# Will this change to a Trainium2 kernel pass its check?

The kernel runs 4 model parts in a row (aimv2, gmlpb, mamba370, rnnt) on the 8 cores of one Trainium2 chip. It is written with Tile and Bass and kept as a source tree under src/, which a build step joins into one file. The check builds it, runs it in the instruction-level simulator with the race detector on, and compares the outputs with a reference. The source before the change passes.

## The change

~~~diff
--- a/src/aimv2/attention.py
+++ b/src/aimv2/attention.py
@@ -69,7 +69,6 @@
         permute(k, range(4))
         k.dve.hold(nc.gpsimd, norm.freed[TILES - 1])
         own = own_rows(k, own_lane)
-        k.pool.hold(nc.gpsimd, k.pool(nc.gpsimd.memset(k["h0"][:], 0.0)))
         rows = vectors.load(k, vector_lane)
         attend.weights(0, 0, lambda j: scores.step(1, 1))
         for b in range(3):
--- a/src/common/consts.py
+++ b/src/common/consts.py
@@ -1,11 +1,10 @@
 from src.common.arena import CONST
-from src.common.dims import ALU, BF16, F32, SEQ, STEPS
+from src.common.dims import ALU, BF16, F32
 PLAN = {
     "ident": (CONST, [128, 128], BF16),
     "ones": (CONST + 256, [128, 128], BF16),
     "causal": (CONST + 512, [128, 128], BF16),
     "identf": (CONST + 768, [128, 128], F32),
-    "sel": (CONST + 1280, [128, STEPS, 32], BF16),
     "eps": (CONST + 2944, [128, 1], F32),
     "fold": (CONST + 2976, [128, 128], F32),
     "fold4": (CONST + 4672, [128, 128], F32),
@@ -43,9 +42,4 @@
     _diagonals(k, "fold4", 0.25, 32)
     _causal(k, "causal")
     _causal(k, "causalf")
-    t, g = k["sel"], k.nc.gpsimd
-    k.pool.hold(g, k.pool(g.memset(t[:], 0.0)))
-    for base in (0, -64):
-        k.pool.hold(g, k.pool(g.affine_select(out=t[:, :, 0:SEQ], in_=t[:, :, 0:SEQ], compare_op=ALU.not_equal, fill=1.0, base=base,
-                                              pattern=[[-SEQ, STEPS], [-1, SEQ]], channel_multiplier=1)))
 
--- a/src/common/vectors.py
+++ b/src/common/vectors.py
@@ -1,18 +1,18 @@
 import concourse.bass as bass
 from src.common.arena import CONST
-from src.common.dims import BF16, F32
+from src.common.dims import BF16, F32, SEQ
 from src.common.pe import flip, flip_out
-FIRST = {"gmlpb_g_a0": 0, "gmlpb_b_a0": 4, "mamba370_g_a": 8, "mamba370_g_o": 16, "taps": 32, "rnnt_g_m": 48, "rnnt_b_m": 52, "rnnt_b_mup": 56}
-ROWS = 72
+FIRST = {"gmlpb_g_a0": 0, "gmlpb_b_a0": 4, "mamba370_g_a": 8, "mamba370_g_o": 16, "taps": 32, "rnnt_g_m": 48, "rnnt_b_m": 52, "rnnt_b_mup": 56, "rnnt_b_in": 72}
+ROWS = 84
 PLAN = {
     "rows": (CONST + 3488, [ROWS, 128], BF16),
-    "cols": (CONST + 3744, [128, ROWS], F32),
+    "cols": (CONST + 1280, [128, ROWS], F32),
     "urows": (CONST + 4032, [16, 96], BF16),
     "ucols": (CONST + 4224, [96, 16], F32),
     "skip": (CONST + 4288, [128, 2], BF16),
     "hdt": (CONST + 4320, [128, 2, 4], BF16),
     "hf": (CONST + 4352, [128, 4], F32),
-    "h0": (CONST + 4384, [128, 128], BF16),
+    "h0": (CONST + 1664, [SEQ, 512], BF16),
     "ghalf": (CONST + 4640, [128, 4], F32),
 }
 def column(k, name, n):
@@ -34,8 +34,7 @@
         lane.dma(start(out=out, in_=ins["mamba370_skip"][h:h + 1].partition_broadcast(64), allow_slow_non_contiguous=True))
     for i, n in enumerate(("dt_bias", "a_log")):
         lane.dma(start(out=k["hdt"][:, i, :], in_=ins[f"mamba370_{n}"].partition_broadcast(128)))
-    for g in range(4):
-        lane.dma(start(out=k["h0"][32 * g:32 * g + 6, :], in_=ins["rnnt_h0"][:, 128 * g:128 * g + 128]))
+    lane.dma(start(out=k["h0"][:], in_=ins["rnnt_h0"]))
     return lane.n
 def turn(k, banks):
     view, c = flip(k, banks[0], k["rows"], ROWS, 1)
--- a/src/mamba370/sequence.py
+++ b/src/mamba370/sequence.py
@@ -65,7 +65,7 @@
         mix.join(3)
         mix.product(3, vd)
         end = mix.finish(1, nc.vector, k.dve)
-        finished(k, ["rrow", "bo", "bmd"], (k.io[0], rows))
+        finished(k, ["bo", "bmd"], (k.io[0], rows))
         finished(k, "send5_0", (k.pool, first))
         finished(k, "send5_1", (k.dve, end))
         first_out(k, 1, k.bank[7])
--- a/src/rnnt/drive.py
+++ b/src/rnnt/drive.py
@@ -1,30 +1,22 @@
-from src.common.dims import A
+from src.common.dims import A, ALU
 from src.common.pe import flip, flip_out, mm
+from src.common.vectors import column
+GATES = (("r", 0, 3), ("n", 2, 5), ("z", 1, 7))
 def drive(k, ready):
-    nc, pe, act, dve = k.nc, k.pe, k.act, k.dve
-    xT, out = k["rxT"], k["drive"]
+    nc, pe, dve, xT = k.nc, k.pe, k.dve, k["rxT"]
     dve.hold(nc.tensor, ready)
-    view, c = flip(k, k.bank[7], k["y2"][0:A, 0:512], A, 4)
+    view, c = flip(k, k.bank[2], k["y2"][0:A, 0:512], A, 4)
     dve.hold(nc.tensor, flip_out(k, xT[:], view, c))
     k.stream.ready(nc.tensor, "rin0", "rin1")
-    for bank, at in ((2, 0), (3, 1)):
-        gates = ((0, 0), (2, 64)) if at == 0 else ((1, 0),)
-        for kt in range(5):
-            for gate, row in gates:
-                ps = k.bank[bank][row:row + A, :]
-                if kt < 4:
-                    last = mm(k, ps, xT[:, kt, :], k[f"rin{kt // 2}"][:, kt % 2, gate, :], kt == 0)
-                else:
-                    last = mm(k, ps, k["ones"][0:1, 0:A], k["rrow"][:, 512 * gate:512 * gate + 512], False, True)
-        c = pe(last)
-        pe.hold(nc.scalar, c)
-        if at == 0:
-            act(nc.scalar.copy(out[0:A, 0, :], k.bank[2][0:A, :]))
-            pe.hold(nc.vector, c)
-            dve(nc.vector.tensor_copy(out[64:64 + A, 0, :], k.bank[2][64:64 + A, :]))
-        else:
-            act(nc.scalar.copy(out[0:A, 1, :], k.bank[3][0:A, :]))
+    bias, done = column(k, "rnnt_b_in", 12), {}
+    for name, gate, bank in GATES:
+        out = k.bank[bank][:, 0:4 * A].rearrange("p (t a) -> p t a", t=4)
+        for t in range(4):
+            for kt in range(4):
+                last = mm(k, out[:, t], k[f"rin{kt // 2}"][:, kt % 2, gate, 128 * t:128 * t + 128], xT[:, kt, :], kt == 0, kt == 3)
+        pe.hold(nc.vector, pe(last))
+        done[name] = dve(nc.vector.tensor_tensor(k[f"drive_{name}"][:], out, bias[:, 4 * gate:4 * gate + 4].unsqueeze(2).to_broadcast([128, 4, A]), ALU.add))
     for h in range(2):
-        k.stream.release(f"rin{h}", pe, c)
-    return [(dve, dve.n), (act, act.n)]
+        k.stream.release(f"rin{h}", pe, pe.n)
+    return done
 
--- a/src/rnnt/last.py
+++ b/src/rnnt/last.py
@@ -1,10 +1,10 @@
 from src.aimv2.down import rest_out
 from src.common.dims import LN_EXP, SIGMOID
-from src.common.pe import Feed, warm
+from src.common.pe import Feed
 from src.common.section import behind, finished, section
 from src.mamba370 import own
+from src.rnnt import loop
 from src.rnnt.drive import drive
-from src.rnnt.loop import loop
 from src.rnnt.mlp import mlp, residual, statistics
 def last(k):
     nc = k.nc
@@ -12,32 +12,32 @@
         nc.scalar.preload_act_table_set(LN_EXP)
         gained, squared = own.gains_out(k)
         k.dve.hold(nc.gpsimd, gained[1])
-        nc.gpsimd.memset(k["trC"][:], 0.0)
-        padded = k.pool(nc.gpsimd.memset(k["hT2"][:], 0.0))
+        padded = k.pool(nc.gpsimd.memset(k["trC"][:], 0.0))
+        state = loop.first(k, k.bank[5])
         first = Feed(own.w_out(k, 0, gained, lambda: k.act.hold(nc.vector, scale), k.bank[2]))
         first.take(8)
         scale = own.sums(k, squared[1], k.bank[1])
         nc.scalar.preload_act_table_set(SIGMOID)
         first.drain()
         ready = k.dve.n
-        ready = drive(k, ready)
+        loop.early(k, state)
+        driven = drive(k, ready)
         k.pool.hold(nc.vector, padded)
         k.stream.issue("rup0")
         k.stream.issue("rdn0")
         half = []
-        rest = Feed(own.w_out(k, 1, gained, lambda: None, k.bank[1]))
-        def between(i, place):
-            if i == 6 and place:
+        rest = Feed(own.w_out(k, 1, gained, lambda: None, k.bank[3]))
+        def between(i):
+            if i == 7:
                 half.append(residual(k, 0, k.dve.n))
-            elif rest.take() < 1:
+            elif not rest.take(2):
                 k.stream.issue("rdn1")
-                warm(k, k.bank[3], 1)
         def after(i):
-            if i == 7:
+            if i == 8:
                 statistics(k, 0, half[0])
-            if i == 0:
+            if i == 1:
                 rest_out(k, k.bank[0])
-        end = loop(k, ready, between, after)
+        end = loop.loop(k, driven, between, after)
         nc.scalar.preload_act_table_set(LN_EXP)
         end = mlp(k, end)
         finished(k, "y3", (k.dve, end))
--- a/src/rnnt/loads.py
+++ b/src/rnnt/loads.py
@@ -17,7 +17,6 @@
 DENSE += [(f"rdn{h}", [128, 8, 512], _plain("rnnt_w_mdown", 0, 512, 1024 * h, 1024 * h + 1024)) for h in range(2)]
 def biases(k, lane):
     start = k.nc.sync.dma_start
-    lane.dma(start(out=k["rrow"][:], in_=k.ins["rnnt_b_in"].unsqueeze(0)))
     for t, name in (("bo", "rnnt_b_o"), ("bmd", "rnnt_b_mdown")):
         for j in range(4):
             lane.dma(start(out=k[t][32 * j:32 * j + 32, :], in_=k.ins[name][128 * j:128 * j + 128].partition_broadcast(32)))
--- a/src/rnnt/loop.py
+++ b/src/rnnt/loop.py
@@ -1,77 +1,71 @@
-from src.common.dims import A, ACT, ALU, SEQ, STEPS
-from src.common.pe import mm
-R, N, Z, TURN = 4, 5, 2, 6
+from src.common.dims import ACT, ALU, SEQ, STEPS
+from src.common.pe import flip, mm
+R, N, Z = 4, 1, 6
 BACK = ((R, 1), (N, 0), (Z, 2))
-DRIVE = {R: (0, 0, 0), N: (64, 0, 128), Z: (0, 1, 0)}
-def turn(k, slot, *terms):
-    nc, pe, dve = k.nc, k.pe, k.dve
-    six = k["ident"][:].rearrange("p (g b) -> p g b", g=4)[:, :, 0:SEQ]
-    out = k.bank[TURN][:, 0:4 * SEQ].rearrange("p (g b) -> p g b", g=4)
-    for i, (term, ready) in enumerate(terms):
-        dve.hold(nc.tensor, ready)
-        last = mm(k, out, term, six, i == 0, i == len(terms) - 1)
-    pe.hold(nc.vector, pe(last))
-    c = dve(nc.vector.tensor_copy(k["hT2"][:, slot % 2, :, 0:SEQ], out))
-    if slot:
-        dve(nc.vector.tensor_copy(k["trC"][:, :, SEQ * (slot - 1):SEQ * slot], out))
-    return c
-def drive_part(k, i, bank, lane, c):
-    row, gate, lo = DRIVE[bank]
-    lane.hold(k.nc.tensor, c)
-    for g in range(4):
-        mm(k, k.bank[bank][32 * g:32 * g + 32, lo:lo + 128], k["sel"][row:row + A, i, :], k["drive"][row:row + A, gate, 128 * g:128 * g + 128], True)
-def loop(k, ready, between, after):
+def _sums(bank):
+    return bank[:, 0:4 * SEQ].rearrange("p (t b) -> p t b", t=4)
+def _slot(t, i):
+    return t[:, :, SEQ * i:SEQ * i + SEQ]
+def _back(k, bank, gate, state, fresh):
+    out = _sums(k.bank[bank])
+    for t in range(4):
+        for kt in range(4):
+            last = mm(k, out[:, t], k[f"rback{kt // 2}"][:, kt % 2, gate, 128 * t:128 * t + 128], state[:, kt, :], fresh and kt == 0, kt == 3)
+    return k.pe(last)
+def _drive(k, bank, name, i, start=True):
+    return mm(k, _sums(k.bank[bank]), k["ident"][:], _slot(k[f"drive_{name}"], i), start)
+def first(k, bank):
+    nc, dve = k.nc, k.dve
+    view, c = flip(k, bank, k["h0"][:], SEQ, 4)
+    k.pe.hold(nc.vector, c)
+    dve(nc.vector.tensor_copy(k["h0T"][:], view))
+    return dve(nc.vector.tensor_copy(k["state0"][:], view))
+def early(k, ready):
+    k.dve.hold(k.nc.tensor, ready)
+    k.stream.ready(k.nc.tensor, "rback0", "rback1")
+    return {bank: _back(k, bank, gate, k["h0T"], True) for bank, gate in BACK if bank != N}
+def loop(k, driven, between, after):
     nc, pe, act, dve = k.nc, k.pe, k.act, k.dve
-    state = [k["state0"], k["state1"]]
-    rg, zg, ng, rn, rn2, zh, omz, nt, zhb, ntb = (k[n] for n in ("rg", "zg", "ng", "rn", "rn2", "zh", "omz", "nt", "zhb", "ntb"))
-    first = dve(nc.vector.tensor_copy(state[0][:], k["h0"][:]))
-    flipped = turn(k, 0, (k["h0"][:], first))
-    for lane, c in ready:
-        lane.hold(nc.tensor, c)
-    k.stream.ready(nc.tensor, "rback0", "rback1")
-    for bank in (R, N, Z):
-        drive_part(k, 0, bank, dve, 0)
+    rg, zg, ng, rn, rn2, gap, part = (k[n] for n in ("rg", "zg", "ng", "rn", "rn2", "gap", "part"))
+    read, moved = {}, 0
     for i in range(STEPS):
-        old, new = state[i % 2], state[1 - i % 2]
-        dve.hold(nc.tensor, flipped)
+        old, new = k[f"state{i % 2}"], k[f"state{1 - i % 2}"]
+        state = _slot(k["trC"], i - 1) if i else k["h0T"]
         done = {}
         for bank, gate in BACK:
-            for kt in range(4):
-                for g in range(4):
-                    w = k[f"rback{kt // 2}"][:, kt % 2, gate, 128 * g:128 * g + 128]
-                    last = mm(k, k.bank[bank][32 * g:32 * g + 32, 0:128], k["hT2"][:, i % 2, kt, :], w, False, kt == 3)
-            done[bank] = pe(last)
+            name = {R: "r", Z: "z"}.get(bank)
+            if name and i:
+                act.hold(nc.tensor, read[bank])
+                _drive(k, bank, name, i)
+            dve.hold(nc.tensor, moved)
+            if name and not i:
+                dve.hold(nc.tensor, driven[name])
+                done[bank] = pe(_drive(k, bank, name, 0, False))
+            else:
+                done[bank] = _back(k, bank, gate, state, not name)
         pe.hold(nc.scalar, done[R])
-        r_read = act(nc.scalar.activation(rg[:], k.bank[R][:, 0:128], ACT.Sigmoid))
+        read[R] = act(nc.scalar.activation(rg[:], _sums(k.bank[R]), ACT.Sigmoid))
+        act.hold(nc.vector, read[R])
+        pe.hold(nc.vector, done[N])
+        dve(nc.vector.tensor_tensor(rn[:], rg[:], _sums(k.bank[N]), ALU.mult))
+        dve.hold(nc.vector)
+        c = dve(nc.vector.tensor_tensor(rn2[:], rn[:], _slot(k["drive_n"], i), ALU.add))
+        dve.hold(nc.scalar, c)
+        c = act(nc.scalar.activation(ng[:], rn2[:], ACT.Tanh))
         pe.hold(nc.scalar, done[Z])
-        z_ready = act(nc.scalar.activation(zg[:], k.bank[Z][:, 0:128], ACT.Sigmoid))
-        z_read = act(nc.scalar.activation(omz[:], k.bank[Z][:, 0:128], ACT.Sigmoid, scale=-1.0))
-        act.hold(nc.vector, r_read)
-        pe.hold(nc.vector, done[N])
-        dve(nc.vector.tensor_tensor(rn[:], rg[:], k.bank[N][:, 0:128], ALU.mult))
+        read[Z] = act(nc.scalar.activation(zg[:], _sums(k.bank[Z]), ACT.Sigmoid))
+        act.hold(nc.vector, c)
+        dve(nc.vector.tensor_tensor(gap[:], old[:], ng[:], ALU.subtract))
+        act.hold(nc.vector, read[Z])
         dve.hold(nc.vector)
-        n_read = dve(nc.vector.tensor_tensor(rn2[:], rn[:], k.bank[N][:, 128:256], ALU.add))
-        dve.hold(nc.scalar, n_read)
-        act(nc.scalar.activation(ng[:], rn2[:], ACT.Tanh))
-        act.hold(nc.vector, z_ready)
-        kept = dve(nc.vector.tensor_tensor(zhb[:], zg[:], old[:], ALU.mult))
-        dve(nc.vector.tensor_tensor(zh[:], zg[:], old[:], ALU.mult))
-        act.hold(nc.vector)
-        added = dve(nc.vector.tensor_tensor(ntb[:], ng[:], omz[:], ALU.mult))
-        dve(nc.vector.tensor_tensor(nt[:], ng[:], omz[:], ALU.mult))
+        dve(nc.vector.tensor_tensor(part[:], zg[:], gap[:], ALU.mult))
+        dve.hold(nc.vector)
+        moved = dve(nc.vector.tensor_tensor(_slot(k["trC"], i), ng[:], part[:], ALU.add))
         if i + 1 < STEPS:
-            drive_part(k, i + 1, R, act, r_read)
-        between(i, 0)
-        if i + 1 < STEPS:
-            drive_part(k, i + 1, N, dve, n_read)
-            drive_part(k, i + 1, Z, act, z_read)
-        between(i, 1)
-        flipped = turn(k, i + 1, (zhb[:], kept), (ntb[:], added))
-        if i + 1 < STEPS:
-            dve.hold(nc.vector, added + 1)
-            dve(nc.vector.tensor_tensor(new[:], nt[:], zh[:], ALU.add))
+            dve(nc.vector.tensor_tensor(new[:], ng[:], part[:], ALU.add))
+        between(i)
         after(i)
     for h in range(2):
         k.stream.release(f"rback{h}", pe, pe.n)
-    return dve.n
+    return moved
 
--- a/src/rnnt/plan.py
+++ b/src/rnnt/plan.py
@@ -1,17 +1,13 @@
 from src.common.arena import EXTRA
 from src.common.arena import WORK as W
-from src.common.dims import A, BF16, F32
-from src.rnnt.config import DIM, GATES
+from src.common.dims import A, BF16, F32, SEQ
 PLAN = {
-    "rrow": (EXTRA + 1024, [1, GATES], BF16),
     "rxT": (W + 41760, [128, 4, A], BF16),
-    "drive": (W + 42272, [128, 2, DIM], BF16),
-    "hT2": (W + 45344, [128, 2, 4, 32], BF16),
-    "zhb": (W + 45856, [128, 128], BF16),
-    "ntb": (W + 46112, [128, 128], BF16),
-    "state0": (W + 48160, [128, 128], F32),
-    "state1": (W + 48672, [128, 128], F32),
-    **{n: (W + 49440 + 512 * i, [128, 128], F32) for i, n in enumerate(("rg", "zg", "ng", "rn", "rn2", "zh", "omz", "nt"))},
+    "drive_r": (W + 42272, [128, 4, A], BF16),
+    "drive_z": (W + 42752, [128, 4, A], BF16),
+    "drive_n": (W + 43232, [128, 4, A], F32),
+    "h0T": (W + 44192, [128, 4, SEQ], BF16),
+    **{n: (W + 44256 + 96 * i, [128, 4, SEQ], F32) for i, n in enumerate(("state0", "state1", "rg", "zg", "ng", "rn", "rn2", "gap", "part"))},
     "trC": (W + 53536, [128, 4, 64], BF16),
     "bo": (EXTRA + 4096, [128, 128], BF16),
     "bmd": (EXTRA + 4352, [128, 128], BF16),
~~~

## Review

Nothing has been printed yet except the change itself, which moves cols and h0 in CONST, drops sel and rewrites the RNN-T loop. Which files make up src/, and how are they named?

~~~text
$ wc -l src/*
     1 src/NAME
    68 src/aimv2/attend.py
    91 src/aimv2/attention.py
    10 src/aimv2/config.py
    69 src/aimv2/dense.py
    28 src/aimv2/down.py
    43 src/aimv2/gate_up.py
    30 src/aimv2/loads.py
    54 src/aimv2/norm.py
    45 src/aimv2/plan.py
    57 src/aimv2/project.py
    38 src/aimv2/qkv.py
    38 src/aimv2/scores.py
   206 src/build.py
    19 src/common/arena.py
    50 src/common/consts.py
    10 src/common/dims.py
    22 src/common/exchange.py
    36 src/common/kit.py
    29 src/common/lanes.py
    15 src/common/norms.py
    30 src/common/outputs.py
    40 src/common/pe.py
    27 src/common/section.py
    44 src/common/stream.py
    44 src/common/vectors.py
     2 src/gmlpb/config.py
    72 src/gmlpb/dense_in.py
    30 src/gmlpb/dense_out.py
    34 src/gmlpb/loads.py
    25 src/gmlpb/plan.py
    29 src/gmlpb/position.py
    30 src/gmlpb/spatial.py
    26 src/main.py
     3 src/mamba370/config.py
    33 src/mamba370/link.py
    12 src/mamba370/loads.py
    58 src/mamba370/mix.py
    50 src/mamba370/own.py
    41 src/mamba370/plan.py
    49 src/mamba370/project.py
    73 src/mamba370/sequence.py
    47 src/mamba370/steps.py
    24 src/mamba370/weights.py
     1 src/rnnt/config.py
    29 src/rnnt/drive.py
    44 src/rnnt/last.py
    24 src/rnnt/loads.py
    76 src/rnnt/loop.py
    98 src/rnnt/mlp.py
    25 src/rnnt/plan.py
    47 src/schedule.py
  2126 total
~~~

The new code calls flip, flip_out, mm and Feed, which no printed line has shown. What do they write in common/pe.py, in which dtype and shape, and what does Feed.take return?

~~~text
$ cat -n src/common/pe.py | sed -n '1,40p'
1	from src.common.dims import ALU, BF16
2	def mm(k, out, lhsT, rhs, start, stop=False):
3	    return k.nc.tensor.matmul(out, lhsT, rhs, start=start, stop=stop, skip_group_check=True)
4	def flip(k, bank, src, n, tiles, width=128):
5	    step = 1024 // tiles
6	    ps = bank[:].bitcast(BF16).rearrange("p (t n) -> p t n", n=step)
7	    for t in range(tiles):
8	        last = k.nc.tensor.transpose(ps[0:width, t, 0:n], src[:, width * t:width * t + width], k["ident"][0:n, 0:n])
9	    return ps[0:width, :, 0:n], k.pe(last)
10	def flip_out(k, out, view, count, cols=None):
11	    k.pe.hold(k.nc.vector, count)
12	    if cols is None:
13	        return k.dve(k.nc.vector.tensor_copy(out, view))
14	    tiles = view.shape[1]
15	    for t in range(tiles):
16	        c = k.dve(k.nc.vector.tensor_scalar(out[:, t, :], view[:, t, :], cols[:, t:t + 1], cols[:, tiles + t:tiles + t + 1], ALU.mult, ALU.add))
17	    return c
18	class Feed:
19	    def __init__(self, *pieces):
20	        self.queue = list(pieces)
21	    def add(self, *pieces):
22	        self.queue += pieces
23	    def take(self, n=1):
24	        for i in range(n):
25	            while self.queue:
26	                try:
27	                    next(self.queue[0])
28	                    break
29	                except StopIteration:
30	                    self.queue.pop(0)
31	            else:
32	                return i
33	        return n
34	    def drain(self):
35	        while self.take():
36	            pass
37	def warm(k, bank, n, columns=512):
38	    for _ in range(n):
39	        last = k.nc.tensor.matmul(bank[:, 0:columns], k["ones"][:], k["ones"][:, 0:1].to_broadcast([128, columns]), start=True, stop=True)
40	    return k.pe(last)
~~~

The change alters finished() arguments in mamba370/sequence.py and, in last.py, the condition on which rdn1 is issued. How do the ready, release and issue calls in common/stream.py order the loads?

~~~text
$ cat -n src/common/stream.py | sed -n '1,44p'
1	from src.common.arena import RING, SLOT, SLOTS
2	from src.common.lanes import Lane
3	from src.common.section import finished
4	class Stream:
5	    def __init__(self, k, loads, slots):
6	        self.k, self.loads, self.next = k, loads, 0
7	        self.lane = [Lane(k.tc, f"slot{s}") for s in range(SLOTS)]
8	        self.slot = {load[0]: s for load, s in zip(loads, slots, strict=True)}
9	        self.holder, self.freed = {}, set()
10	        self.credit, self.arrival = {}, {}
11	        k.lanes += self.lane
12	        k.loose |= set(self.lane)
13	    def restart(self):
14	        self.credit, self.arrival = {}, {}
15	    def take(self, engine):
16	        name, shape, _ = self.loads[self.next]
17	        s = self.slot[name]
18	        old = self.holder.get(s)
19	        assert old is None or old in self.freed, f"{name} would overwrite {old}, which is still in use"
20	        for lane, count in self.credit.pop(s, ()):
21	            lane.hold(engine, count)
22	        self.holder[s] = name
23	        self.next += 1
24	        return self.k.place(name, RING + SLOT * s, shape)
25	    def issue(self, upto):
26	        k = self.k
27	        while upto not in self.holder.values() or self.holder[self.slot[upto]] != upto:
28	            name, _, parts = self.loads[self.next]
29	            t, lane = self.take(k.nc.sync), self.lane[self.slot[name]]
30	            for where, src in parts(k):
31	                lane.dma(k.nc.sync.dma_start(out=t[where], in_=src))
32	            self.arrival[name] = lane.n
33	            finished(k, name, (lane, lane.n))
34	    def ready(self, engine, *names):
35	        for name in names:
36	            if name in self.arrival:
37	                self.lane[self.slot[name]].hold(engine, self.arrival[name])
38	    def release(self, name, lane, count, last=True):
39	        s = self.slot[name]
40	        arrived = [(self.lane[s], self.arrival[name])] if name in self.arrival else []
41	        finished(self.k, name, *arrived, (lane, count))
42	        if last:
43	            self.credit[s] = ((lane, count),)
44	            self.freed.add(name)
~~~

The order of sections and loads is unread. In which order does schedule.py place the sections and loads?

~~~text
$ cat -n src/schedule.py | sed -n '1,47p'
1	from src.aimv2 import loads as aimv2_loads
2	from src.aimv2.attention import attention
3	from src.aimv2.dense import dense
4	from src.common import exchange, outputs
5	from src.common.dims import AB, ABC
6	from src.gmlpb import loads as gmlpb_loads
7	from src.gmlpb.dense_out import dense_out
8	from src.gmlpb.spatial import spatial
9	from src.mamba370 import loads as mamba_loads
10	from src.mamba370.sequence import sequence
11	from src.rnnt.last import last
12	from src.rnnt import loads as rnnt_loads
13	LOADS = [*gmlpb_loads.POSITION, *aimv2_loads.FIRST, *mamba_loads.W_IN, *aimv2_loads.DOWN[0], *gmlpb_loads.W_IN, *gmlpb_loads.W_OUT,
14	         *aimv2_loads.DOWN[1], *mamba_loads.W_OUT[0], *rnnt_loads.GATES, *mamba_loads.W_OUT[1], *rnnt_loads.DENSE]
15	SLOT = [*range(14), 1,
16	        0, 2, 3,
17	        4, 5, 6,
18	        7, 8, 9, 10, 11,
19	        12, 13, 1,
20	        0, 2,
21	        7, 8, 9, 10,
22	        11, 3,
23	        7, 8, 0, 2, 11]
24	def run(k):
25	    outs = k.outs
26	    attention(k)
27	    turn = "R e S t -> S e R t"
28	    exchange.send(k, (k["recv1a"][:], k["send1a"][:], turn), (k["recv1b"][:], k["send1b"][:], turn))
29	    dense(k)
30	    exchange.send(k, (k["recv2"][:], k["gvn"][:].rearrange("p (s f) -> p s f", s=8), "R t S f -> S t R f"))
31	    spatial(k)
32	    exchange.send(k, *[(k[f"recv3_{q}"][:], k[f"send3_{q}"][:], "R f S t -> S f R t") for q in range(2)])
33	    dense_out(k)
34	    exchange.send(k, (k["recv4"][:], k["send4"][:], "R p q l -> S p R q l"))
35	    sequence(k)
36	    exchange.send(k, *[(k[f"recv5_{f}"][:], k[f"send5_{f}"][:], "R p S l -> S p R l") for f in range(2)])
37	    last(k)
38	    arrived = k.nc.gpsimd.tensor_copy(k["ghalf"][0:1, 0:1], k["sq"][0:1, 0, 0, 0:1])
39	    with k.tc.issue_after(arrived.ins):
40	        y1, first = outputs.gather(k, ("y1_all", k["y1"][:]), ("y0_first", k["y0_0"][:]))
41	    y2, = outputs.gather(k, ("y2_all", k["y2"][:]))
42	    rest, = outputs.gather(k, ("y0_rest", k["y0_1"][:]))
43	    outputs.store(k, outs[1], y1, ABC)
44	    outputs.store(k, outs[0], first, ABC)
45	    outputs.store(k, outs[2], y2, AB)
46	    outputs.store_last(k, outs[0], rest)
47	    outputs.store_halves(k, outs[3], outputs.gather_halves(k, k["y3"]))
~~~

The change shows sel at CONST+1280 and next eps at CONST+2944, and pe.py lines 4-9 flip into a bank as BF16. Hazards: bytes W+42272 to W+45120 shared, bytes of the old sel shared, banks 1-7 overwritten early, start flags per slice with a later accumulate, stream issue of rdn1. Which other tiles lie in CONST?

~~~text
$ grep -rnE 'CONST \+|CONST,' src
src/aimv2/plan.py:2:from src.common.arena import CONST, EXTRA, RECV
src/aimv2/plan.py:25:    "mx": (CONST + 5216, [128, 10, 4], F32),
src/aimv2/plan.py:26:    "nm": (CONST + 5376, [128, 10], F32),
src/aimv2/plan.py:27:    "rinv": (CONST + 5440, [128, 12], F32),
src/common/consts.py:4:    "ident": (CONST, [128, 128], BF16),
src/common/consts.py:5:    "ones": (CONST + 256, [128, 128], BF16),
src/common/consts.py:6:    "causal": (CONST + 512, [128, 128], BF16),
src/common/consts.py:7:    "identf": (CONST + 768, [128, 128], F32),
src/common/consts.py:8:    "sel": (CONST + 1280, [128, STEPS, 32], BF16),
src/common/consts.py:9:    "eps": (CONST + 2944, [128, 1], F32),
src/common/consts.py:10:    "fold": (CONST + 2976, [128, 128], F32),
src/common/consts.py:11:    "fold4": (CONST + 4672, [128, 128], F32),
src/common/consts.py:12:    "scrap": (CONST + 5184, [128, 1], F32),
src/common/consts.py:13:    "causalf": (CONST + 5504, [128, 128], F32),
src/common/consts.py:14:    "onef": (CONST + 6016, [128, 1], F32),
src/common/consts.py:15:    "heads": (CONST + 6048, [12, 4], BF16),
src/common/vectors.py:8:    "rows": (CONST + 3488, [ROWS, 128], BF16),
src/common/vectors.py:9:    "cols": (CONST + 3744, [128, ROWS], F32),
src/common/vectors.py:10:    "urows": (CONST + 4032, [16, 96], BF16),
src/common/vectors.py:11:    "ucols": (CONST + 4224, [96, 16], F32),
src/common/vectors.py:12:    "skip": (CONST + 4288, [128, 2], BF16),
src/common/vectors.py:13:    "hdt": (CONST + 4320, [128, 2, 4], BF16),
src/common/vectors.py:14:    "hf": (CONST + 4352, [128, 4], F32),
src/common/vectors.py:15:    "h0": (CONST + 4384, [128, 128], BF16),
src/common/vectors.py:16:    "ghalf": (CONST + 4640, [128, 4], F32),
~~~

The new drive, h0T and state tiles lie from W+42272 on according to the change; who else lies there is unread. Which tiles does mamba370/plan.py place in WORK?

~~~text
$ cat -n src/mamba370/plan.py | sed -n '1,41p'
1	from src.common.arena import EXTRA, RECV
2	from src.common.arena import WORK as W
3	from src.common.dims import AB, BF16, CORES, F32
4	from src.mamba370.config import DIM, T
5	PLAN = {
6	    "dtap": (W + 41728, [128, 16, 128], BF16),
7	    "hn": (W + 16896, [AB, 512], BF16),
8	    "mjunk": (W + 17920, [AB, 512], BF16),
9	    "send4": (W + 18944, [128, 4, AB], BF16),
10	    "mstats": (W + 64896, [128, 8], F32),
11	    "recv4": (RECV + 8704, [128, CORES, 4, AB], BF16),
12	    "mhT": (W + 20448, [128, 4, T], BF16),
13	    "pre": (W + 24544, [128, 4, 516], BF16),
14	    "u": (W + 28672, [128, 4, T], BF16),
15	    "zs": (W + 9728, [128, 2, T], BF16),
16	    **{n: (EXTRA + 64 * i, [128, 4, 4], F32) for i, n in enumerate(("xb", "ab", "da", "runp"))},
17	    "parts": (EXTRA + 256, [128, 4, 12], BF16),
18	    "run3": (W + 47872, [12, T], BF16),
19	    "th0": (W + 49920, [128, T], BF16),
20	    "th1": (W + 50944, [128, T], BF16),
21	    "runc": (W + 51968, [128, 4, 4], F32),
22	    "dtc": (W + 52032, [128, 4, 4], F32),
23	    "vd": (W + 52096, [128, 4, 4, 64], BF16),
24	    "gtd": (W + 54144, [128, 4, 128], BF16),
25	    "gto": (W + 55168, [128, 768], BF16),
26	    "fdd0": (W + 56704, [128, 4, 128], BF16),
27	    "fdo0": (W + 57728, [128, 768], BF16),
28	    "fdo1": (W + 16896, [128, 768], BF16),
29	    "fdd1": (W + 18432, [128, 4, 128], BF16),
30	    "dg": (W + 59264, [128, 4, 128], F32),
31	    **{f"ltd{i}": (W + 61312 + 1024 * i, [128, 4, 128], BF16) for i in range(2)},
32	    **{f"lto{i}": (W + (63360 if i == 0 else 8192), [128, 768], BF16) for i in range(2)},
33	    "mix": (W + 6144, [128, T], F32),
34	    "send5_0": (EXTRA + 6144, [128, CORES, AB], BF16),
35	    "send5_1": (EXTRA + 7168, [128, CORES, AB], BF16),
36	    "recv5_0": (RECV + 12800, [128, CORES, AB], BF16),
37	    "recv5_1": (RECV + 13824, [128, CORES, AB], BF16),
38	    "mg": (W + 24576, [128, 2, CORES, AB], BF16),
39	    "sq": (W + 26624, [128, 2, CORES, AB], BF16),
40	    "y2": (W + 22528, [AB, DIM], BF16),
41	}
~~~

The Feed in last.py, on own.w_out into bank 3, now calls rest.take(2) at every step but step 7. How many pieces does w_out in mamba370/own.py yield, which tiles and banks does it touch, and on what does it wait?

~~~text
$ cat -n src/mamba370/own.py | sed -n '1,50p'
1	from src.common.dims import AB, ACT, ALU
2	from src.common.pe import flip, flip_out
3	from src.common.norms import rstd
4	from src.common.section import finished
5	from src.common.vectors import column
6	from src.mamba370.config import INNER
7	def norm_in(k, ready, bank):
8	    nc, dve, act, y, st = k.nc, k.dve, k.act, k["y1"], k["mstats"]
9	    dve.hold(nc.vector, ready)
10	    c = dve(nc.vector.scalar_tensor_tensor(k["mjunk"][:], y[0:AB, :], 1 / 512, y[0:AB, :], ALU.mult, ALU.mult, accum_out=st[0:AB, 0:1]))
11	    act.hold(nc.vector, rstd(k, st[0:AB, 1:2], st[0:AB, 0:1], [(dve, c)]))
12	    c = dve(nc.vector.tensor_scalar(k["hn"][:], y[0:AB, :], st[0:AB, 1:2], None, ALU.mult))
13	    dve.hold(nc.tensor, c)
14	    view, c = flip(k, bank, k["hn"][:], AB, 4)
15	    return flip_out(k, k["send4"][:], view, c)
16	def gains_out(k):
17	    nc, g = k.nc, column(k, "mamba370_g_o", 16).rearrange("p (c f) -> p f c", f=2)
18	    gained, squared = [], []
19	    for f in range(2):
20	        m = k[f"recv5_{f}"]
21	        gained.append(k.dve(nc.vector.tensor_tensor(k["mg"][:, f], m[:], g[:, f].unsqueeze(2).to_broadcast([128, 8, AB]), ALU.mult)))
22	        squared.append(k.act(nc.scalar.activation(k["sq"][:, f], m[:], ACT.Square)))
23	    return gained, squared
24	def sums(k, squared, bank):
25	    nc, pe, st = k.nc, k.pe, k["mstats"]
26	    k.act.hold(nc.tensor, squared)
27	    for q in range(16):
28	        last = nc.tensor.matmul(bank[0:AB, 0:1], k["sq"][:, q // 8, q % 8, :], k["ones"][:, 0:1], start=q == 0, stop=q == 15)
29	    c = pe(last)
30	    finished(k, "sq", (k.act, squared), (pe, c))
31	    pe.hold(nc.vector, c)
32	    c = k.dve(nc.vector.tensor_scalar(st[0:AB, 4:5], bank[0:AB, 0:1], 1 / INNER, None, ALU.mult))
33	    return rstd(k, st[0:AB, 5:6], st[0:AB, 4:5], [(k.dve, c)])
34	def w_out(k, n, gained, scale, bank):
35	    nc, pe = k.nc, k.pe
36	    for q in range(16):
37	        if q % 8 == 0:
38	            k.dve.hold(nc.tensor, gained[q // 8])
39	            k.stream.ready(nc.tensor, f"mwo{n}0", f"mwo{n}1")
40	        tile = 2 * (q % 8) + q // 8
41	        last = nc.tensor.matmul(bank[0:AB, :], k["mg"][:, q // 8, q % 8, :], k[f"mwo{n}{tile // 8}"][:, tile % 8, :], start=q == 0, stop=q == 15)
42	        if q == 15:
43	            c = pe(last)
44	            for h in range(2):
45	                k.stream.release(f"mwo{n}{h}", pe, c)
46	            pe.hold(nc.vector, c)
47	            scale()
48	            c = k.dve(nc.vector.scalar_tensor_tensor(k["y2"][:, 512 * n:512 * n + 512], bank[0:AB, :], k["mstats"][0:AB, 5:6], k["y1"][0:AB, :], ALU.mult, ALU.add))
49	            finished(k, "y2", (k.dve, c))
50	        yield
~~~

The changed loop lets several slices of one bank each begin with start and later adds the drive with start false at step 0. What do the docs say about the start flag of a matmul and what it clears in PSUM?

~~~text
$ grep -rnE 'start=|start flag|accumulat|zero region|pending' docs
(library or docs, not printed)
~~~

plan.py of mamba370 puts dtap at W+41728; own.py lines 36-50 show 16 pieces per w_out. The docs grep pointed to 02-psum.md line 13 and 06-advanced-details.md line 154 for the start flag. What does 02-psum.md say about has_written in the lines that name it?

~~~text
$ grep -rnE 'has_written|zero region|first_mm' docs/trainium-docs/memories/02-psum.md
(library or docs, not printed)
~~~

The tiles at W+42272 to W+45120 overlap dtap of mamba370/plan.py line 6 by address; dims, the other users of dtap and the gmlpb tiles in WORK are unread. Where are A, SEQ, STEPS and OWN set, and who names dtap, y1, cols or h0?

~~~text
$ grep -rnE 'SEQ.*=|\bA, |OWN =|"dtap"|"y1"|"h0"|"cols"|\(W \+ .*gmlpb|"sel"|"rrow"|rest_out' src
src/aimv2/down.py:26:def rest_out(k, bank):
src/aimv2/config.py:1:from src.common.dims import A, AB, B, C, D
src/aimv2/config.py:8:CLASSES = [(0, 0, 480, "send1a", 0, 8, 0, A), (0, 480, 32, "send1a", 0, 8, A, B), (1, 0, 256, "send1a", 0, 8, AB, C),
src/aimv2/attention.py:72:        k.pool.hold(nc.gpsimd, k.pool(nc.gpsimd.memset(k["h0"][:], 0.0)))
src/aimv2/loads.py:2:from src.common.dims import A, AB, ABC, B, C, D
src/aimv2/loads.py:14:DOWN = [[(f"down{n}{j}", [128, 8, 512], _down(n, j, cnt)) for j, cnt in enumerate((8, 8, 6))] for n in range(2)]
src/aimv2/loads.py:23:    lane.dma(nc.gpsimd.dma_start(out=abc[0:A, :], in_=x[0:480, :].rearrange("(i r) f -> i r f", i=10)[:, bass.ds(pid * 6, 6), :]))
src/aimv2/attend.py:3:from src.common.dims import A, ACT, BF16, CORES, STEPS
src/schedule.py:40:        y1, first = outputs.gather(k, ("y1_all", k["y1"][:]), ("y0_first", k["y0_0"][:]))
src/common/outputs.py:2:from src.common.dims import A, AB, ABC, BF16, CORES, D, SEQ
src/common/outputs.py:19:        start(out=_rows(out[0:480, :]), in_=g[:, 0:A, :].rearrange("c (i j) f -> c i (j f)", j=SEQ))
src/common/dims.py:6:STEPS, SEQ = 10, 6
src/common/dims.py:7:A, B, C, D = 60, 4, 32, 64
src/common/dims.py:8:AB, ABC, OWN = A + B, A + B + C, A + B + C + D
src/common/consts.py:8:    "sel": (CONST + 1280, [128, STEPS, 32], BF16),
src/common/consts.py:46:    t, g = k["sel"], k.nc.gpsimd
src/common/consts.py:49:        k.pool.hold(g, k.pool(g.affine_select(out=t[:, :, 0:SEQ], in_=t[:, :, 0:SEQ], compare_op=ALU.not_equal, fill=1.0, base=base,
src/common/consts.py:50:                                              pattern=[[-SEQ, STEPS], [-1, SEQ]], channel_multiplier=1)))
src/common/vectors.py:9:    "cols": (CONST + 3744, [128, ROWS], F32),
src/common/vectors.py:15:    "h0": (CONST + 4384, [128, 128], BF16),
src/common/vectors.py:19:    return k["cols"][:, FIRST[name]:FIRST[name] + n]
src/common/vectors.py:38:        lane.dma(start(out=k["h0"][32 * g:32 * g + 6, :], in_=ins["rnnt_h0"][:, 128 * g:128 * g + 128]))
src/common/vectors.py:42:    flip_out(k, k["cols"][:].unsqueeze(1), view, c)
src/gmlpb/plan.py:8:    "y1": (W + 15552, [ABC, DIM], BF16),
src/gmlpb/dense_out.py:9:        prod, y = k["prod"], k["y1"]
src/gmlpb/dense_out.py:26:        finished(k, "y1", (dve, c))
src/gmlpb/loads.py:1:from src.common.dims import A, AB, ABC, CORES, rows_a
src/gmlpb/loads.py:10:        for lo, n in ((A, 4), (AB, 32)):
src/gmlpb/position.py:1:from src.common.dims import A, AB, ABC, BF16
src/mamba370/mix.py:1:from src.common.dims import A, AB, ACT, ALU, CORES, STEPS
src/mamba370/project.py:1:from src.common.dims import A, AB, ACT, ALU, CORES, STEPS
src/mamba370/project.py:35:            last = nc.tensor.matmul(bank[:], k["dtap"][:, 4 * f + j, :], k["pre"][:, f, 1 + j:513 + j], start=j == 0, stop=j == 3)
src/mamba370/sequence.py:68:        finished(k, ["rrow", "bo", "bmd"], (k.io[0], rows))
src/mamba370/plan.py:6:    "dtap": (W + 41728, [128, 16, 128], BF16),
src/mamba370/own.py:8:    nc, dve, act, y, st = k.nc, k.dve, k.act, k["y1"], k["mstats"]
src/mamba370/own.py:48:            c = k.dve(nc.vector.scalar_tensor_tensor(k["y2"][:, 512 * n:512 * n + 512], bank[0:AB, :], k["mstats"][0:AB, 5:6], k["y1"][0:AB, :], ALU.mult, ALU.add))
src/mamba370/weights.py:23:        last = nc.vector.tensor_scalar(k["dtap"][:, j, :], k["ident"][:], column(k, "taps", 16)[:, j:j + 1], None, ALU.mult)
src/rnnt/drive.py:7:    view, c = flip(k, k.bank[7], k["y2"][0:A, 0:512], A, 4)
src/rnnt/drive.py:14:                ps = k.bank[bank][row:row + A, :]
src/rnnt/drive.py:18:                    last = mm(k, ps, k["ones"][0:1, 0:A], k["rrow"][:, 512 * gate:512 * gate + 512], False, True)
(53 lines in all)
~~~

gmlpb tiles may also lie near W+42272. Which tiles does gmlpb/plan.py place in WORK?

~~~text
$ cat -n src/gmlpb/plan.py | sed -n '1,25p'
1	from src.common.arena import EXTRA, RECV
2	from src.common.arena import WORK as W
3	from src.common.dims import ABC, BF16, CORES, F32
4	from src.gmlpb.config import DIM, HALF, T
5	WPP = [W + 12352, W + 13888, W + 16640, W + 18176, *(EXTRA + 1536 * i for i in range(4))]
6	PLAN = {
7	    **{f"wpp{i}": (WPP[i], [ABC, CORES, ABC], BF16) for i in range(8)},
8	    "y1": (W + 15552, [ABC, DIM], BF16),
9	    "wposT": (W + 20480, [ABC, CORES, T], BF16),
10	    "gs": (W + 41728, [ABC, HALF], BF16),
11	    "bs": (W + 44800, [ABC, HALF], BF16),
12	    "brow": (W + 47872, [128, HALF], BF16),
13	    "gxn": (W + 50976, [ABC, DIM], BF16),
14	    "ghT": (W + 52000, [128, 4, ABC], BF16),
15	    "gstats": (W + 52768, [ABC, 32], F32),
16	    "gv": (W + 52896, [ABC, HALF], BF16),
17	    "send3_0": (W + 52896, [ABC, CORES, ABC], BF16),
18	    "send3_1": (W + 54432, [ABC, CORES, ABC], BF16),
19	    "prod": (W + 55968, [ABC, 16, ABC], BF16),
20	    "gvn": (W + 59040, [ABC, HALF], BF16),
21	    "uT": (W + 62112, [ABC, 16, ABC], BF16),
22	    "recv2": (RECV + 2560, [ABC, CORES, 192], BF16),
23	    "recv3_0": (RECV + 5632, [ABC, CORES, ABC], BF16),
24	    "recv3_1": (RECV + 7168, [ABC, CORES, ABC], BF16),
25	}
~~~

02-psum.md lines 105-135 say that start clears bits over a whole bank by quadrants. What do 02-psum.md lines 103-165 fix for a later start-false matmul on columns whose bits a neighbour's start cleared?

~~~text
$ cat -n docs/trainium-docs/memories/02-psum.md | sed -n '103,165p'
(library or docs, not printed)
~~~

02-psum.md lines 111-131 and 156 show that a later slice's start clears the bits of earlier slices, so a start-false matmul overwrites them; line 156 records that no error was raised in its measurement, and mm skips the group check (pe.py 3). The start bits in banks 4 and 6 at step 0 remain as the hazard that fires. Do the outputs differ from the reference as traced?

## Verdict

1. The change transposes the recurrence: four 6-column slices per gate share one bank (R 4, N 1, Z 6); sel, rrow and hT2 go.
2. Memory: cols ends at CONST+1280+336=1616; h0 is 1664+1024=2688, below eps at 2944 (consts.py 9). The nine state tiles end at W+44256+864=45120; dtap and gs overlap by address, but the grep printed dtap uses in mamba370 alone. That hazard is closed, apart from section entry waits, which are likely as before.
3. Banks: loop holds driven r and z before bank 3 and 7 are reused; early holds both h0 copies before bank 5; moved covers N. That hazard is closed.
4. Stream: w_out yields 16 pieces (own.py 36-50). Two per step at i=0-6 and 8 consume them; i=9 gets 0 and issues rdn1. That hazard is closed.
5. Start bits: formerly drive_part started each quadrant once and the back products accumulated. For i>0, banks 4 and 6 still get one start over 24 columns before the back products. At i=0, early starts slices t=0 to 3 one after another; each start clears has_written over the whole bank (02-psum.md 124-131, 156), so after t=3 the bits of slices 0-2 are clear. _drive(..., 0, False) then overwrites slices 0-2 and adds to slice 3 alone. The h0 back product is lost for three quarters of r and z; no error is raised. New state and y3 are wrong, likely beyond tolerance, which was not printed.

Forecast: wrong values.

## The check

~~~text
tile_stack_aimv2_gmlpb_mamba370_rnnt.py: 49 modules, 1942 lines
Relative error of output 0 in the simulator: 3.386e-03
Relative error of output 1 in the simulator: 5.366e-03
Relative error of output 2 in the simulator: 7.172e-03
Relative error of output 3 in the simulator: 2.828e-02
E   AssertionError: relative error 2.827639e-02 > 2e-2 in output 3
E   assert 0.028276388773107928 < 0.02
1 failed
~~~

## Finding the cause

The run answered that outputs 0 to 2 pass and output 3 alone misses, with relative error 2.828e-02 against 2e-2, in agreement with the lost h0 product at step 0. Does one start per bank in _back, at t=0 and kt=0, bring output 3 below 2e-2?

Output 3 is what schedule.py line 47 stores from y3. In rnnt/loop.py the change's _back sets start at kt == 0 of each of the four slices t when fresh, and early calls it so for banks 4 and 6. Each start clears the has_written bits of the whole 2 KiB bank, so after the start of t=3 the bits of t=0 to 2 are clear while their data remain. At i=0 the loop then adds the input drive with _drive(..., 0, False), a start-false matmul over all 24 columns: it overwrites slices 0 to 2 and accumulates on slice 3 alone. Gates r and z of step 0 lose the h0 product in three of four slices.

~~~diff
--- a/src/rnnt/loop.py
+++ b/src/rnnt/loop.py
@@ -10,7 +10,7 @@
     out = _sums(k.bank[bank])
     for t in range(4):
         for kt in range(4):
-            last = mm(k, out[:, t], k[f"rback{kt // 2}"][:, kt % 2, gate, 128 * t:128 * t + 128], state[:, kt, :], fresh and kt == 0, kt == 3)
+            last = mm(k, out[:, t], k[f"rback{kt // 2}"][:, kt % 2, gate, 128 * t:128 * t + 128], state[:, kt, :], fresh and t == 0 and kt == 0, kt == 3)
     return k.pe(last)
 def _drive(k, bank, name, i, start=True):
     return mm(k, _sums(k.bank[bank]), k["ident"][:], _slot(k[f"drive_{name}"], i), start)
~~~

The kernel should pass: the start at t=0 clears the bank's bits once, each later slice overwrites on its first matmul and sets its bits, and the step-0 drive then accumulates on all four slices. Output 3 likely falls below 1e-2, and outputs 0 to 2 should stay as printed.

~~~text
tile_stack_aimv2_gmlpb_mamba370_rnnt.py: 49 modules, 1942 lines
Relative error of output 0 in the simulator: 3.386e-03
Relative error of output 1 in the simulator: 5.366e-03
Relative error of output 2 in the simulator: 7.172e-03
Relative error of output 3 in the simulator: 8.438e-03
1 passed
~~~

## Why

In src/rnnt/loop.py the change's _back, called with fresh by early, set start on the first matmul of each of four column slices in banks 4 and 6. Per 02-psum.md, on TRN2 a start clears the has_written bits of its whole bank in the quadrants written; columns it does not write keep their data, and a later start-false matmul overwrites them. So at step 0 _drive overwrote slices 0 to 2 of r and z and added to slice 3 alone. Output 3 missed at 2.828e-02; with one start per bank it passed at 8.438e-03. That edit also altered bank 1, so the runs do not isolate banks 4 and 6. In these runs output 3 missed when the start of another slice of the same bank fell between a step-0 gate slice's products and the start-false addition to them, and held when none did.

Read before the verdict: src/common/pe.py:1-40, src/common/stream.py:1-44, src/schedule.py:1-47, src/mamba370/plan.py:1-41, src/mamba370/own.py:1-50, src/gmlpb/plan.py:1-25, docs/trainium-docs/memories/02-psum.md:103-165.
